# Will this change to a Trainium2 kernel pass its check?

The kernel runs 3 model parts in a row (ditxl, bertb, codegen350) on the 8 cores of one Trainium2 chip. It is written with Tile and Bass and kept as a source tree under src/, which a build step joins into one file. The check builds it, runs it in the instruction-level simulator with the race detector on, and compares the outputs with a reference. The source before the change passes.

## The change

~~~diff
--- a/src/bertb/config.py
+++ b/src/bertb/config.py
@@ -9,5 +9,5 @@
 B_V, B_O, G_A, B_A, B_DOWN, G_M, B_M, B_Q, B_K = 0, 6, 12, 18, 24, 30, 36, 42, 44
 C_GA, C_BA, C_UP, C_DOWN, ROWS = 46, 54, 62, 66, 74
 BROWS, WQKV, WO = 18, 20, 23
-WUP, WDN = (25, 26, 27, 28), (30, 31, 32, 33)
+WUP, WDN = (25, 26, 27, 28), (29, 30, 31, 32)
 
--- a/src/codegen350/config.py
+++ b/src/codegen350/config.py
@@ -5,5 +5,5 @@
 EPS = 1e-5
 PIECE = 24
 GROUP = 8
-KEYS = (34, 35, 24, 29)
+KEYS = (34, 35, 24, 33)
 
--- a/src/schedule.py
+++ b/src/schedule.py
@@ -75,14 +75,14 @@
     up.gelu(k, 1, 2, 3), up.gelu(k, 1, 3, 1), up.gelu(k, 1, 4, 2)
     ff.up(k), ff.residual(k)
     k.act.preload_act_table_set("natural_log_exp_and_others")
-    keys.turns(k, 3, (6, 7))
+    down.down(k, 1, 0, 2)
     ff.down(k)
-    keys.turned(k, k.pe, 5)
     ff.ln_start(k)
-    down.down(k, 1, 0, 2)
+    keys.turns(k, 3, (0, 3))
     ff.ln_end(k)
     cqkv.hand_over(k)
     k.pool.wait_ge(k.s.x_hand_c, exchange.RECV)
+    keys.turned(k, k.pe, 5)
     out.rows(k, 0)
     down.down(k, 1, 2, 7)
     rot.rotation(k, 5)
--- a/src/stream_order.py
+++ b/src/stream_order.py
@@ -18,11 +18,11 @@
     b.up(k, 2)
     wait(s.x_hand1, RECV)
     wait(s.op_pe, 10)
-    b.up(k, 3), g.keys(k, 3), b.down(k, 0)
+    b.up(k, 3), b.down(k, 0), b.down(k, 1)
     wait(s.x_bmix, RECV)
-    b.down(k, 1), b.down(k, 2)
+    b.down(k, 2)
     wait(s.rd_pe, 3)
-    b.down(k, 3), g.keys(k, 0)
+    b.down(k, 3), g.keys(k, 3), g.keys(k, 0)
     wait(s.bo_pe, 3)
     g.qkv(k)
     wait(s.up_pe, 10)
~~~

## Review

The change renumbers the loads of the four down slots (29 to 32 instead of 30 to 33), swaps KEYS slot 29 for 33, and reorders turns and turned in src/schedule.py. What does the current src/schedule.py place around these lines?

~~~text
$ cat -n src/schedule.py | sed -n '1,80p'
1	from concourse import mybir
2	from src.bertb import ff, qkv as bqkv
3	from src.bertb import heads as bheads
4	from src.bertb import oproj as boproj
5	from src.bertb import out as bout
6	from src.codegen350 import ff as cff
7	from src.codegen350 import keys, rot, scores
8	from src.codegen350 import qkv as cqkv
9	from src import stream_order as stream
10	from src.codegen350.load import COUNTS
11	from src.plan import FIRST, LOADED, SCORES, SECOND, SUM
12	from src.common import exchange, setup
13	from src.common.warm import warm
14	from src.ditxl import columns, down, heads, ln1, load, mod, oproj, out, own, qkv, up
15	BF, ACT = mybir.dt.bfloat16, mybir.ActivationFunctionType
16	def first_vectors(k):
17	    mod.silu(k)
18	    load.short_rows(k)
19	    columns.first_biases(k, 6)
20	    mod.first(k, 7)
21	    load.late_rows(k)
22	def start(k):
23	    k.act.preload_act_table_set("exp_and_others")
24	    setup.constants(k)
25	    load.early(k)
26	    qkv.fixed(k)
27	    mod.cond(k, 7)
28	    k.act.preload_act_table_set("natural_log_exp_and_others")
29	    ln1.ln1(k, lambda: first_vectors(k), lambda: mod.first_total(k, 7))
30	    mod.first_columns(k, 7)
31	    mod.apply_first(k)
32	def ditxl(k):
33	    heads.run(k)
34	    oproj.send_mix(k)
35	    mod.second_total(k, 4)
36	    own.own_rows(k, 4)
37	    bqkv.columns(k, 4)
38	    warm(k, 6, 4)
39	    oproj.project(k, 0), oproj.ln2_start(k, 0), oproj.ln2_end(k, 0), oproj.send_h2(k, 0)
40	    oproj.project(k, 1)
41	    up.up(k, 0)
42	    oproj.ln2_start(k, 1)
43	    up.up(k, 1)
44	    oproj.ln2_end(k, 1), oproj.send_h2(k, 1)
45	    k.act.preload_act_table(ACT.Gelu_apprx_tanh)
46	    up.up(k, 2)
47	    bqkv.fixed(k)
48	    down.residual(k, 0)
49	    down.down(k, 0, 0, 6)
50	    down.down(k, 0, 6, 9)
51	    down.total(k, 0, 0), bqkv.hand_over(k, 0)
52	    down.total(k, 0, 1), bqkv.hand_over(k, 1)
53	    for m in range(2):
54	        up.late(k, m, m + 1), up.gelu(k, 1, m, m + 1)
55	    k.act.preload_act_table_set("natural_log_exp_and_others")
56	def bertb(k):
57	    bqkv.products(k), bqkv.empty(k)
58	    bheads.run(k, lambda: (down.total(k, 0, 2), boproj.residual(k)))
59	    boproj.send_mix(k, 8)
60	    up.late(k, 2, 3)
61	    k.pe.wait_ge(k.s.up_act, 6)
62	    up.late(k, 3, 1)
63	    k.pe.wait_ge(k.s.at_mix, 8)
64	    keys.turns(k, 0, (0, 4, 5))
65	    keys.turned(k, k.pe, 3)
66	    boproj.project(k)
67	    k.pe.wait_ge(k.s.up_act, 7)
68	    up.late(k, 4, 2, 0, 4)
69	    boproj.ln_start(k)
70	    up.late(k, 4, 2, 4)
71	    boproj.ln_end(k)
72	    warm(k, 0, 6)
73	    rot.ranks(k), rot.masks(k)
74	    k.act.preload_act_table(ACT.Gelu_apprx_tanh)
75	    up.gelu(k, 1, 2, 3), up.gelu(k, 1, 3, 1), up.gelu(k, 1, 4, 2)
76	    ff.up(k), ff.residual(k)
77	    k.act.preload_act_table_set("natural_log_exp_and_others")
78	    keys.turns(k, 3, (6, 7))
79	    ff.down(k)
80	    keys.turned(k, k.pe, 5)
~~~

Lines 78 to 80 of src/schedule.py hold turns(k, 3, (6, 7)), ff.down and turned(k, k.pe, 5); line 64 holds turns(k, 0, (0, 4, 5)). What follows line 80?

~~~text
$ cat -n src/schedule.py | sed -n '80,130p'
80	    keys.turned(k, k.pe, 5)
81	    ff.ln_start(k)
82	    down.down(k, 1, 0, 2)
83	    ff.ln_end(k)
84	    cqkv.hand_over(k)
85	    k.pool.wait_ge(k.s.x_hand_c, exchange.RECV)
86	    out.rows(k, 0)
87	    down.down(k, 1, 2, 7)
88	    rot.rotation(k, 5)
89	    k.pe.wait_ge(k.s.bd_act, 5)
90	    k.pe.wait_ge(k.s.ro_act, 1)
91	    keys.turns(k, 5, (6, 7, 0))
92	    bout.rows(k, 3)
93	    keys.turned(k, k.pe, 8)
94	    down.residual(k, 1)
95	def codegen350(k):
96	    cqkv.ln_start(k)
97	    down.down(k, 1, 7, 8)
98	    cqkv.ln_end(k)
99	    k.pe.wait_ge(k.s.cl_act, 2)
100	    keys.turns(k, 8, (6, 7, 1))
101	    k.pe.wait_ge(k.s.cr_dve, rot.ROT)
102	    k.pe.wait_ge(k.s.ro_act, 2)
103	    keys.turned(k, k.pe, 11)
104	    cqkv.products(k)
105	    k.pe.wait_ge(k.s.br_act, 1)
106	    down.down(k, 1, 8, 9)
107	    keys.turns(k, 11, (6,))
108	def codegen350_scores(k):
109	    k.act.preload_act_table(ACT.Gelu_apprx_tanh)
110	    k.pe.wait_ge(k.s.dn_dve, 18)
111	    cff.up(k, 0, 2)
112	    keys.turned(k, k.pe, 12)
113	    scores.scores(k)
114	    cff.up(k, 2, 4), cff.gelu(k)
115	    k.act.preload_act_table_set("natural_log_exp_and_others")
116	    k.pe.wait_ge(k.s.cq_dve, 4)
117	    for p in range(3):
118	        down.total(k, 1, p)
119	    out.rows(k, 1)
120	def codegen350_end(k):
121	    scores.maximum(k)
122	    scores.exps(k)
123	    cff.share_start(k)
124	    cff.share_down(k, 0)
125	    k.pe.wait_ge(k.s.ro_act, 4)
126	    scores.values(k)
127	    cff.share_down(k, 1)
128	    cff.share(k)
129	def program(k):
130	    tc, nc, s, t = k.tc, k.nc, k.s, k.t
~~~

Lines 78 to 80 place the key turns before ff.down. What do keys.turns and keys.turned do with their last arguments, banks or counts?

~~~text
$ cat -n src/codegen350/keys.py | sed -n '1,60p'
1	from src.common.kernel import BF
2	from src.common.stream import RING
3	from src.codegen350 import config as c
4	GROUPS = c.B // c.GROUP
5	def tile(k, b):
6	    t = k.t
7	    return (t.c_k0, t.c_k1, t.c_k2, t.c_k3)[b // c.PIECE], b % c.PIECE
8	def key_t(k, b):
9	    v, i = tile(k, b)
10	    return v[:, i, :]
11	ORDER = (6, 7, 8, 9, 10, 11, 0, 1, 2, 3, 4, 5)
12	def turn(k, r, bank):
13	    s, pe, engine = k.s, k.pe, (k.act, k.dve)[r % 2]
14	    first = c.GROUP * ORDER[r]
15	    v, i = tile(k, first)
16	    if i == 0:
17	        n = c.KEYS[first // c.PIECE]
18	        pe.wait_ge(k.ring[n % RING], 16 * (n // RING + 1))
19	    ps = k.bank(bank, dt=BF)
20	    for b in range(c.GROUP):
21	        last = pe.transpose(ps[:, 128 * b : 128 * b + 128], v[:, i + b, :], k.t.ident[:])
22	    last.then_inc(s.ck_pe, 1)
23	    engine.wait_ge(s.ck_pe, r + 1)
24	    out, src = v[:, i : i + c.GROUP, :], ps.rearrange("p (b n) -> p b n", n=128)
25	    if engine is k.act:
26	        engine.copy(out, src).then_inc(s.ck_act, 1)
27	    else:
28	        engine.tensor_copy(out, src).then_inc(s.ck_dve, 1)
29	def turns(k, first, banks):
30	    for i, bank in enumerate(banks):
31	        turn(k, first + i, bank)
32	def turned(k, engine, n):
33	    engine.wait_ge(k.s.ck_act, (n + 1) // 2)
34	    engine.wait_ge(k.s.ck_dve, n // 2)
~~~

The last lines showed that turn 3 waits on ring[n % RING] for n = KEYS[3]; turns 3 and 4 use banks 6 and 7 before and 0 and 3 after the change. The diff moves g.keys(k, 3) and b.down calls in src/stream_order.py. What is the whole stream order, with its waits?

~~~text
$ cat -n src/stream_order.py | sed -n '1,60p'
1	from src.bertb import load as b
2	from src.codegen350 import load as g
3	from src.common.exchange import RECV
4	from src.ditxl import load as d
5	def stream(k):
6	    s, wait = k.s, k.sp.wait_ge
7	    d.first(k)
8	    d.rows(k)
9	    d.second(k)
10	    b.rows(k)
11	    b.first(k)
12	    g.rows(k)
13	    g.keys(k, 2)
14	    wait(s.x_mix0, RECV)
15	    b.up(k, 0), b.up(k, 1)
16	    wait(s.at_pv, 2)
17	    wait(s.x_h2_02, RECV)
18	    b.up(k, 2)
19	    wait(s.x_hand1, RECV)
20	    wait(s.op_pe, 10)
21	    b.up(k, 3), g.keys(k, 3), b.down(k, 0)
22	    wait(s.x_bmix, RECV)
23	    b.down(k, 1), b.down(k, 2)
24	    wait(s.rd_pe, 3)
25	    b.down(k, 3), g.keys(k, 0)
26	    wait(s.bo_pe, 3)
27	    g.qkv(k)
28	    wait(s.up_pe, 10)
29	    g.keys(k, 1)
30	    wait(s.bu_pe, 3)
31	    g.ff(k, 0)
32	    wait(s.x_hand_c, RECV)
33	    wait(s.bd_pe, 2)
34	    for i in range(4):
35	        g.values(k, i)
36	    g.ff(k, 1), g.out(k)
37	    wait(s.late_v, 96)
~~~

The ring numbers are issued in rising order with the new WDN and KEYS. The schedule shows ff.up, ff.residual, ff.down, ff.ln_start and ff.ln_end around the moved turns. Which banks and waits do these have in src/bertb/ff.py?

~~~text
$ cat -n src/bertb/ff.py | sed -n '1,80p'
1	from src.common.kernel import ACT, ALU
2	from src.common.norm_t import Norm, affine, center, copies, mean_pe, scaled, variance
3	from src.common.stream import RING
4	from src.bertb import config as c
5	UP, DOWN, STATS = (0, 3, 1), (4, 5), (6, 7)
6	PER = c.HC // 3
7	def up(k):
8	    t, s, pe, act = k.t, k.s, k.pe, k.act
9	    pe.wait_ge(s.rows_u, 16)
10	    at = lambda q, i: k.bank(UP[q])[:, c.L * i : c.L * i + c.L]
11	    for q in range(3):
12	        if q:
13	            pe.wait_ge(s.up_act, 7 + q)
14	        for i in range(PER):
15	            m = PER * q + i
16	            pe.matmul(at(q, i), t.b_up[:], t.ident[: c.HC, m : m + 1].to_broadcast([c.HC, c.L]), start=i == 0, stop=False, skip_group_check=True)
17	    for q in range(3):
18	        for i in range(PER):
19	            m = PER * q + i
20	            if m % 6 == 0:
21	                n = c.WUP[m // 6]
22	                w = (t.b_wup0, t.b_wup1, t.b_wup2, t.b_wup3)[m // 6]
23	                pe.wait_ge(k.ring[n % RING], 16 * (n // RING + 1))
24	            for j in range(c.KC):
25	                if m == 0:
26	                    pe.wait_ge(s.bo_dve, 7 + j)
27	                last = pe.matmul(at(q, i), w[:, j, 128 * (m % 6) : 128 * (m % 6) + 128], t.b_x1[:, j, :], start=False, stop=j == c.KC - 1, skip_group_check=True)
28	        last.then_inc(s.bu_pe, 1)
29	        act.wait_ge(s.bu_pe, q + 1)
30	        act.activation(t.b_hid[:, PER * q : PER * q + PER, :], k.bank(UP[q])[:, : PER * c.L].rearrange("p (m l) -> p m l", l=c.L), ACT.Gelu_apprx_tanh).then_inc(s.bu_act, 1)
31	def residual(k):
32	    t, s, dve = k.t, k.s, k.dve
33	    dve.wait_ge(s.bo_dve, 12)
34	    dve.tensor_tensor(t.b_x1b[:], t.b_x1[:], t.b_cols[:, c.B_DOWN : c.B_DOWN + 6].unsqueeze(2).to_broadcast([128, c.KC, c.L]), ALU.add).then_inc(s.bd_dve, 1)
35	def down(k):
36	    t, s, pe, dve = k.t, k.s, k.pe, k.dve
37	    for q in range(3):
38	        pe.wait_ge(s.bu_act, q + 1)
39	        for n in ((0, 1), (2,), (3,))[q]:
40	            n = c.WDN[n]
41	            pe.wait_ge(k.ring[n % RING], 16 * (n // RING + 1))
42	        for f in range(c.KC):
43	            out = k.bank(DOWN[f // 3])[:, c.L * (f % 3) : c.L * (f % 3) + c.L]
44	            for j in range(PER * q, PER * q + PER):
45	                w = (t.b_wdn0, t.b_wdn1, t.b_wdn2, t.b_wdn3)[j // 6]
46	                last = pe.matmul(out, w[:, j % 6, 128 * f : 128 * f + 128], t.b_hid[:, j, :], start=j == 0 and f % 3 == 0, stop=j == c.HC - 1, skip_group_check=True)
47	            if q == 2 and f % 3 == 2:
48	                last.then_inc(s.bd_pe, 1)
49	    dve.wait_ge(s.bd_dve, 1)
50	    for g in range(2):
51	        dve.wait_ge(s.bd_pe, g + 1)
52	        f = slice(3 * g, 3 * g + 3)
53	        out = k.bank(DOWN[g])[:, : 3 * c.L].rearrange("p (f l) -> p f l", l=c.L)
54	        dve.tensor_tensor(t.b_r[:, f, :], out, t.b_x1b[:, f, :], ALU.add).then_inc(s.bd_dve, 1)
55	def ln(k):
56	    t, s = k.t, k.s
57	    return Norm(t.b_r[:], t.b_rb[:], t.b_c[:], t.b_sq[:], t.b_rstd[:], t.b_t[:], t.eps5[:], c.D, STATS, (s.bd_pe, s.bd_dve, s.bd_act), {"pe": 2, "dve": 1, "act": 0})
58	def ln_start(k):
59	    m = ln(k)
60	    copies(k, m, 2), mean_pe(k, m, 2), center(k, m, 2)
61	def ln_end(k):
62	    m, t = ln(k), k.t
63	    variance(k, m, 2), scaled(k, m, 2), affine(k, m, 2, t.b_y[:], t.b_cols[:, c.G_M : c.G_M + 6], t.b_cols[:, c.B_M : c.B_M + 6])
~~~

The schedule shows down.down(k, 1, 0, 2) moving ahead of ff.down. Which bank, waits and counts does down.down have in src/ditxl/down.py?

~~~text
$ cat -n src/ditxl/down.py | sed -n '1,80p'
1	from src.common import exchange
2	from src.common.kernel import ALU
3	from src.common.stream import RING
4	from src.ditxl import config as c
5	BANKS = ((0, 4, 5), (1, 2, 3))
6	SUM_BANKS = ((6, 7, 6), (1, 2, 1))
7	def down(k, u, first, last_chunk):
8	    t, s, pe, dve = k.t, k.s, k.pe, k.dve
9	    if first == 0:
10	        if u == 0:
11	            for i in (c.WDN, c.WDN + 1):
12	                pe.wait_ge(k.ring[i % RING], 16 * (i // RING + 1))
13	            pe.wait_ge(s.op_act, 12)
14	        else:
15	            dve.wait_ge(s.sent_ff, 3 * exchange.SENT)
16	    for m in range(first, last_chunk):
17	        if m >= 3:
18	            pe.wait_ge(s.dn_dve, 9 * u + m - 2)
19	        ps = k.bank(BANKS[u][m % 3])[:, :384]
20	        for j, n in enumerate(c.CHUNKS):
21	            if m == 0:
22	                pe.wait_ge(s.up_act, 5 * u + j + 1)
23	            mm = pe.matmul(ps, t.d_wdn[:n, j, 128 * m : 128 * m + 128], t.d_hid[:n, j, :], start=j == 0, stop=j == 4)
24	        mm.then_inc(s.dn_pe, 1)
25	        dve.wait_ge(s.dn_pe, 9 * u + m + 1)
26	        dve.tensor_copy(t.d_part[:, :, m, :], ps.rearrange("p (s l) -> p s l", s=8)).then_inc(s.dn_dve, 1)
27	        if m % 3 == 2:
28	            p = m // 3
29	            k.pool.wait_ge(s.dn_dve, 9 * u + m + 1)
30	            f = slice(m - 2, m + 1)
31	            exchange.scatter(k, (t.d_pr0, t.d_pr1)[u][:, :, f, :], t.d_part[:, :, f, :], getattr(s, f"x_ff_{u}{p}"), "R p S m l -> S p R m l", s.sent_ff)
32	def residual(k, u):
33	    t, dve = k.t, k.dve
34	    dve.tensor_tensor(t.d_r[:, u], t.d_r[:, u], t.d_mbd[:].unsqueeze(2).to_broadcast([128, c.KC, c.L]), ALU.add).then_inc(k.s.rd_dve, 1)
35	def total(k, u, p):
36	    t, s, pe, dve = k.t, k.s, k.pe, k.dve
37	    ps = k.bank(SUM_BANKS[u][p])[:, : 3 * c.L]
38	    f = slice(3 * p, 3 * p + 3)
39	    pe.wait_ge(getattr(s, f"x_ff_{u}{p}"), exchange.RECV)
40	    if u == 0:
41	        pe.wait_ge(s.up_act, 5)
42	    else:
43	        pe.wait_ge(s.dn_dve, 18)
44	    if p == 2:
45	        pe.wait_ge(s.rd_dve, 10 * u + 4)
46	    for r in range(8):
47	        mm = pe.matmul(ps, t.ident[:], (t.d_pr0, t.d_pr1)[u][:, r, f, :], start=r == 0, stop=r == 7)
48	    mm.then_inc(s.rd_pe, 1)
49	    dve.wait_ge(s.rd_pe, 3 * u + p + 1)
50	    if p == 0:
51	        dve.wait_ge(s.rd_dve, 10 * u + 1)
52	    for m in range(3):
53	        j = 3 * p + m
54	        dve.scalar_tensor_tensor(t.d_y[:, u, j, :], ps[:, c.L * m : c.L * m + c.L], t.d_mod[:, 3, j : j + 1], t.d_r[:, u, j, :], ALU.mult, ALU.add).then_inc(s.rd_dve, 1)
~~~

The lines showed down u=1 m=0 writing bank 1 and UP[2] in ff.py line 5 as bank 1, read by act at line 30; PE in down.py waits there on up_act. ff.py line 30 increments bu_act and line 38 waits on it; is there any other place in src/ where bu_act is waited on, one that could order bank 1 before the moved down.down?

~~~text
$ grep -rnE 'bu_act|bu_pe' src
src/common/sems.py:9:    "rows_b rows_u bc_pe bc_dve bf_dve x_hand0 x_hand1 bq_pe bq_act bq_dve x_bmix bo_pe bo_dve bo_act bu_pe bu_act bd_pe bd_dve bd_act br_pe br_act x_y1_0"
src/stream_order.py:30:    wait(s.bu_pe, 3)
src/bertb/ff.py:28:        last.then_inc(s.bu_pe, 1)
src/bertb/ff.py:29:        act.wait_ge(s.bu_pe, q + 1)
src/bertb/ff.py:30:        act.activation(t.b_hid[:, PER * q : PER * q + PER, :], k.bank(UP[q])[:, : PER * c.L].rearrange("p (m l) -> p m l", l=c.L), ACT.Gelu_apprx_tanh).then_inc(s.bu_act, 1)
src/bertb/ff.py:38:        pe.wait_ge(s.bu_act, q + 1)
~~~

The grep shows ff.py line 38 as the lone pe wait on bu_act; no other orders bank 1. down.down with u=1 waits up_act 6 to 10 at line 22 of src/ditxl/down.py. Which act instructions of src/ditxl/up.py raise up_act, and from which banks do they read?

~~~text
$ cat -n src/ditxl/up.py | sed -n '1,50p'
1	from src.common import exchange
2	from src.common.kernel import ACT
3	from src.common.stream import RING
4	from src.ditxl import config as c
5	BANKS = (1, 2, 3, 6, 7)
6	def up(k, p):
7	    t, s, pe = k.t, k.s, k.pe
8	    if p == 0:
9	        pe.wait_ge(k.ring[c.WUP % RING], 16 * (c.WUP // RING + 1))
10	    pe.wait_ge(getattr(s, f"x_h2_0{p}"), exchange.RECV)
11	    for m, n in enumerate(c.CHUNKS):
12	        for j in range(3 * p, 3 * p + 3):
13	            last = pe.matmul(k.bank(BANKS[m])[:n, :384], t.d_wup[:, j, 128 * m : 128 * m + n], t.d_h2a0[:, :, j, :], start=j == 0, stop=j == c.KC - 1)
14	        if p == c.PIECES - 1:
15	            last.then_inc(s.up_pe, 1)
16	    if p == c.PIECES - 1:
17	        for m in range(5):
18	            gelu(k, 0, m, BANKS[m])
19	def gelu(k, u, m, bank):
20	    t, s, act, n = k.t, k.s, k.act, c.CHUNKS[m]
21	    act.wait_ge(s.up_pe, 5 * u + m + 1)
22	    act.activation(t.d_hid[:n, m, :], k.bank(bank)[:n, :384], ACT.Gelu_apprx_tanh, bias=t.d_cols[:n, c.B_UP + m : c.B_UP + m + 1]).then_inc(s.up_act, 1)
23	def late(k, m, bank, first=0, last_chunk=c.KC):
24	    t, s, pe, n = k.t, k.s, k.pe, c.CHUNKS[m]
25	    if m == 0:
26	        for p in range(c.PIECES):
27	            pe.wait_ge(getattr(s, f"x_h2_1{p}"), exchange.RECV)
28	        k.act.wait_ge(s.dn_pe, 9)
29	    for j in range(first, last_chunk):
30	        last = pe.matmul(k.bank(bank)[:n, :384], t.d_wup[:, j, 128 * m : 128 * m + n], t.d_h2a1[:, :, j, :], start=j == 0, stop=j == c.KC - 1)
31	    if last_chunk == c.KC:
32	        last.then_inc(s.up_pe, 1)
~~~

Values of sizes L, HC and KC decide the bank columns used. How do the config files set these?

~~~text
$ grep -rnE '^[A-Z_0-9, ]*\b(L|HC|KC|M|CHUNKS|B|T)\b[A-Z_0-9, ]* = ' src
src/ditxl/config.py:1:D, T, E, FF = 1152, 768, 72, 4608
src/ditxl/config.py:2:KC = 9
src/ditxl/config.py:7:CHUNKS = [128, 128, 128, 128, 64]
src/ditxl/config.py:8:L = 48
src/bertb/config.py:1:D, T, E, FF = 768, 384, 64, 3072
src/bertb/config.py:2:KC, NT, L = 6, 3, 48
src/bertb/config.py:6:HC = 24
src/codegen350/config.py:1:D, B, E = 1024, 96, 64
src/codegen350/config.py:2:KC, XC = 8, 6
~~~

src/schedule.py line 129 begins program. How does it wrap the phases?

~~~text
$ cat -n src/schedule.py | sed -n '129,170p'
129	def program(k):
130	    tc, nc, s, t = k.tc, k.nc, k.s, k.t
131	    k.y0 = [nc.dram_tensor(f"y0_rows{u}", [384, 1152], BF) for u in range(2)]
132	    k.y1 = nc.dram_tensor("y1_rows", [384, 768], BF)
133	    def store(*pairs):
134	        for arm in tc.SwitchCoreId([mybir.EngineType.SP], n=128):
135	            if arm.logical % 8 == 0:
136	                for out, src in pairs:
137	                    nc.sync.dma_start(out, src)
138	    used = lambda names: [v[:] for n, v in vars(t).items() if n in names]
139	    first = {(s.enda, 1): used(FIRST) + [k.psum[:]], (s.got0, 1): [k.y0[0][:, :], k.y1[:, :]]}
140	    for n, tensors in LOADED.items():
141	        first[getattr(s, n), COUNTS[n]] = used(tensors)
142	    with tc.tile_critical(name="layers", done=first):
143	        stream.stream(k)
144	        start(k)
145	        ditxl(k)
146	        bertb(k)
147	        codegen350(k)
148	        k.dve.wait_ge(s.ck_act, 6)
149	        k.dve.wait_ge(s.cq_act, 2)
150	        k.dve.memset(t.c_nm[:], 0.0).then_inc(s.enda, 1)
151	        exchange.wait_rank0(k.sp, [s.x_y0_0], 1, s.sent0, s.own0)
152	        exchange.wait_rank0(k.sp, [s.x_y1_0], 1, s.sent1, s.own1)
153	        k.sp.nop().then_inc(s.got0, 1)
154	    store((k.outs[0][384:768, :], k.y0[0][:, :]), (k.outs[1][:, :], k.y1[:, :]))
155	    with tc.tile_critical(name="scores", done={(s.end1, 1): used(SCORES) + [k.psum[:]], (s.got1, 1): [k.y0[1][:, :]]}):
156	        codegen350_scores(k)
157	        k.dve.wait_ge(s.cf_act, 4)
158	        k.dve.memset(t.c_nm[:], 0.0).then_inc(s.end1, 1)
159	        exchange.wait_rank0(k.sp, [s.x_y0_1], 1, s.sent2, s.own2)
160	        k.sp.nop().then_inc(s.got1, 1)
161	    store((k.outs[0][0:384, :], k.y0[1][:, :]))
162	    with tc.tile_critical(name="codegen350", done={(s.end, 1): used(SECOND) + [k.psum[:]]}):
163	        codegen350_end(k)
164	        k.dve.memset(t.c_nm[:], 0.0).then_inc(s.end, 1)
165	    with tc.tile_critical(name="sum", done={(s.end2, 1): used(SUM) + [k.psum[:]]}):
166	        cff.finish(k)
167	        k.sp.wait_ge(s.x_out, exchange.RECV)
168	        k.sp.nop().then_inc(s.end2, 1)
169	        k.pool.wait_ge(s.sent, 10 * exchange.SENT)
170	        k.pool.wait_ge(s.sent_h2, 6 * exchange.SENT)
~~~

The tile_critical block at src/schedule.py lines 142 to 153 holds the phases up to codegen350(k); later blocks hold the rest. Which lines of docs describe tile_critical?

~~~text
$ grep -rnE tile_critical docs
(library or docs, not printed)
~~~

The documentation grep pointed to 02-tile.md line 118: between the instructions in a tile_critical body, Tile puts no waits of its own. The dve wait at down.py line 15 now comes earlier. Which lines of src/ raise or wait on sent_ff and dn_pe, so that a cycle can be excluded?

~~~text
$ grep -rnE 'sent_ff|dn_pe|SENT\b|RECV =' src
src/ditxl/down.py:15:            dve.wait_ge(s.sent_ff, 3 * exchange.SENT)
src/ditxl/down.py:24:        mm.then_inc(s.dn_pe, 1)
src/ditxl/down.py:25:        dve.wait_ge(s.dn_pe, 9 * u + m + 1)
src/ditxl/down.py:31:            exchange.scatter(k, (t.d_pr0, t.d_pr1)[u][:, :, f, :], t.d_part[:, :, f, :], getattr(s, f"x_ff_{u}{p}"), "R p S m l -> S p R m l", s.sent_ff)
src/ditxl/up.py:28:        k.act.wait_ge(s.dn_pe, 9)
src/ditxl/oproj.py:58:            k.pool.wait_ge(s.sent_h2, exchange.SENT * p)
src/schedule.py:169:        k.pool.wait_ge(s.sent, 10 * exchange.SENT)
src/schedule.py:170:        k.pool.wait_ge(s.sent_h2, 6 * exchange.SENT)
src/schedule.py:171:        k.pool.wait_ge(s.sent_ff, 6 * exchange.SENT)
src/common/exchange.py:2:RECV = 16
src/common/exchange.py:3:SENT = 16
src/common/sems.py:4:    "x_mix0 x_mix1 op_pe op_dve op_act x_h2_00 x_h2_01 x_h2_02 x_h2_10 x_h2_11 x_h2_12 up_pe up_act dn_pe dn_dve "
src/common/sems.py:14:NAMES = ["su_pool", "su_fix", "enda", "got0", "end1", "got1", "end", "end2", "late_q", "late_u", "late_f", "late_v", "sent", "sent_h2", "sent_ff", "sent0", "own0", "sent1", "own1", "sent2", "own2", "at_pe", "at_max", "at_row", "at_exp", "at_pv", "at_mix", *DITXL, *BERTB, *CODEGEN350, *STREAM]
~~~

The sent_ff grep shows the dve wait in down.py line 15 is met by the u=0 scatters. Bank 1 stays unguarded: ff.py line 30 reads it, and down.py line 23 overwrites it. Does the check report that pair?

## Verdict

1. The change moves down.down(k, 1, 0, 2) ahead of ff.down, turns 3 and 4 to banks 0 and 3 after ff.ln_start, and renumbers the ring loads.
2. Ring: stream_order.py issues 28 to 34 in rising order, and keys.py line 17 and ff.py line 40 read the new numbers. c_k3 loads later, and turn 3 waits for its ring. Closed.
3. Turn banks 0 and 3 are UP[0] and UP[1]; ff.down makes pe wait for bu_act 3 first (ff.py line 38). out.rows and down m=2 follow turned. Closed.
4. Blocking: pe and dve both take down.down before ff.down now, and sent_ff comes from the earlier u=0 scatters. No cycle found.
5. Bank 1: ff.up q=2 fills UP[2], bank 1, columns 0 to 383 (8 x 48), and act reads it in the gelu at ff.py line 30. down m=0 writes bank 1, columns 0 to 383. Formerly pe waited for bu_act 3 in ff.down first. Now it waits only on up_act 6 to 10 (down.py line 22), raised by act before that gelu. bu_act is waited on only at ff.py line 38, now later, and Tile adds no wait between instructions of the tile_critical body. Nothing orders the write after the read, so this fires as a data race.

Forecast: data race.

## The check

~~~text
tile_stack_ditxl_bertb_codegen350.py: 43 modules, 1842 lines
E   concourse.bass_interp.WorkerRaceCondition: Worker process crashed during simulation: 1 (exit code 1), 2 (exit code 1), 3 (exit code 1), 4 (exit code 1), 5 (exit code 1), 6 (exit code 1), 7 (exit code 1), 8 (exit code 1)
E   Worker 1 raised bass_rust.PsumBankConflict: PSUM bank conflict (core 0): Activation READ(banks) and the earlier PE WRITE(banks) both use PSUM bank 1, partitions 0-31, and nothing orders them: the earlier instruction is PE instruction #1165 and engine Activation is only synchronized with PE instructions through #1163. Two engines may not access one 2048-byte PSUM bank within the same 32-partition quadrant at the same time, reads included and whether or not their bytes overlap (here partitions 0-127 on PE and 0-127 on Activation): the bank is one single-ported RAM per partition and the hardware does not arbitrate. On trn2 the NEFF runs to completion and NRT reports TRAINIUM_NC_ERROR_TYPE_PSUM_COLLISION (NRT_EXEC_COMPLETED_WITH_ERR, code 1004), a colliding read can return corrupted data and a colliding Activation or DVE write is mostly dropped; measured for every pairing of a PE write, an Activation read or write and a DVE read or write in one block, clean across quadrants and across banks. Order the two with a semaphore wait, or put them on different banks. (neuron-cc's scheduler f
E   Prior Instruction I-3817 :  PE Matmult wait:S[up_act]>=7 out=[dt.float32@banks_set+512:[[4096, 128], [1, 384]]] in=[dt.bfloat16@timed_kernel/d_hid_156_set+384:[[1920, 128], [1, 384]], dt.bfloat16@timed_kernel/d_wdn_172_set+1152:[[5760, 128], [1, 128]]] start_tensor_calc=False stop_tensor_calc=False tile_size=(128, 128) tile_position=(0, 0)  layer=timed_kernel
E   Current Instruction I-3809 : ACT Activation wait:S[bu_pe]>=3 out=[dt.bfloat16@timed_kernel/b_hid_177_set+768:[[1152, 128], [1, 384]]] in=[dt.float32@banks_set+512:[[4096, 128], [1, 384]], 0, 1, 0] func=ActivationFunctionType.Gelu_apprx_tanh  update:S[bu_act]++1 layer=timed_kernel
E   Prior WRITE AP: PhysicalAccessPattern(ap=[[4096, 128], [1, 384]], offset=512, dtype=dt.float32, dynamic_ap_info=None, memref='banks', memsetref='banks_set', shape_register=None, bass_ap=None)
E   Current READ AP: PhysicalAccessPattern(ap=[[4096, 128], [1, 384]], offset=512, dtype=dt.float32, dynamic_ap_info=None, memref='banks', memsetref='banks_set', shape_register=None, bass_ap=None)
E   Prior Instruction Traceback:
E     File "test_sim_stack_ditxl_bertb_codegen350.py", line 1161, in test_tile_stack_ditxl_bertb_codegen350
E       _rtest()
E     File "test_sim_stack_ditxl_bertb_codegen350.py", line 867, in test_tile_stack_ditxl_bertb_codegen350
E       _ret = tile_stack_ditxl_bertb_codegen350_kernel(tc, ins, outs)
E     File "src/main.py:27, in tile_stack_ditxl_bertb_codegen350_kernel
E       schedule__program(k)
E     File "src/schedule.py:146, in schedule__program
E       schedule__bertb(k)
E     File "src/schedule.py:78, in schedule__bertb
E       ditxl_down__down(k, 1, 0, 2)
E     File "src/ditxl/down.py:23, in ditxl_down__down
E       mm = pe.matmul(ps, t.d_wdn[:n, j, 128 * m : 128 * m + 128], t.d_hid[:n, j, :], start=j == 0, stop=j == 4)
E   Current Instruction Traceback:
E     File "test_sim_stack_ditxl_bertb_codegen350.py", line 1161, in test_tile_stack_ditxl_bertb_codegen350
E       _rtest()
E     File "test_sim_stack_ditxl_bertb_codegen350.py", line 867, in test_tile_stack_ditxl_bertb_codegen350
E       _ret = tile_stack_ditxl_bertb_codegen350_kernel(tc, ins, outs)
E     File "src/main.py:27, in tile_stack_ditxl_bertb_codegen350_kernel
E       schedule__program(k)
E     File "src/schedule.py:146, in schedule__program
E       schedule__bertb(k)
E     File "src/schedule.py:76, in schedule__bertb
E       bertb_ff__up(k), bertb_ff__residual(k)
E     File "src/bertb/ff.py:30, in bertb_ff__up
E       act.activation(t.b_hid[:, bertb_ff__PER * q : bertb_ff__PER * q + bertb_ff__PER, :], k.bank(bertb_ff__UP[q])[:, : bertb_ff__PER * bertb_config__L].rearrange("p (m l) -> p m l", l=bertb_config__L), common_kernel__ACT.Gelu_apprx_tanh).then_inc(s.bu_act, 1)
E   (The other workers' errors are in this exception's `raised`, and on stderr.)
1 failed
~~~

## Finding the cause

Yes: the check names bank 1, the ff.py line 30 gelu against the down.py line 23 matmul. A free bank for UP[2] would keep the overlap. Which banks does src/bertb/oproj.py use, and who reads 6 and 7 last before ff.up?

~~~text
$ cat -n src/bertb/oproj.py | sed -n '1,60p'
1	from src.common import exchange
2	from src.common.kernel import ALU, BF
3	from src.common.norm_t import Norm, affine, center, copies, mean_pe, scaled, variance
4	from src.common.stream import RING
5	from src.bertb import config as c
6	TURN, GROUP, STATS = 0, (4, 5), (6, 7)
7	def residual(k):
8	    t, s, dve = k.t, k.s, k.dve
9	    dve.wait_ge(s.rd_dve, 7)
10	    dve.wait_ge(s.bc_dve, 1)
11	    dve.tensor_tensor(t.b_xb[:], t.d_y[:, 0, : c.KC, :], t.b_cols[:, c.B_O : c.B_O + 6].unsqueeze(2).to_broadcast([128, c.KC, c.L]), ALU.add).then_inc(s.bo_dve, 1)
12	def send_mix(k, at_mix):
13	    k.pool.wait_ge(k.s.at_mix, at_mix)
14	    exchange.scatter(k, k.t.b_mr[:], k.t.b_mix[:], k.s.x_bmix, "R (S b) i f -> S (i b) R f")
15	def project(k):
16	    t, s, pe, dve = k.t, k.s, k.pe, k.dve
17	    ps = k.bank(TURN, dt=BF)[:, : c.KC * c.L].rearrange("p (f l) -> p f l", l=c.L)
18	    pe.wait_ge(s.x_bmix, exchange.RECV)
19	    for f in range(c.KC):
20	        last = pe.transpose(ps[:, f, :], t.b_mr[:, f, :], t.ident[: c.L, : c.L])
21	    last.then_inc(s.bo_pe, 1)
22	    dve.wait_ge(s.bo_pe, 1)
23	    dve.tensor_tensor(t.b_mT[:], ps, t.b_cols[:, c.B_V : c.B_V + 6].unsqueeze(2).to_broadcast([128, c.KC, c.L]), ALU.add).then_inc(s.bo_dve, 1)
24	    pe.wait_ge(k.ring[c.WO % RING], 16 * (c.WO // RING + 1))
25	    pe.wait_ge(s.bo_dve, 2)
26	    for g in range(2):
27	        out = k.bank(GROUP[g])[:, : 3 * c.L]
28	        for m in range(3):
29	            f = 3 * g + m
30	            for j in range(c.KC):
31	                last = pe.matmul(out[:, c.L * m : c.L * m + c.L], t.b_wo[:, j, 128 * f : 128 * f + 128], t.b_mT[:, j, :], start=j == 0, stop=j == c.KC - 1)
32	        last.then_inc(s.bo_pe, 1)
33	        dve.wait_ge(s.bo_pe, 2 + g)
34	        f = slice(3 * g, 3 * g + 3)
35	        dve.tensor_tensor(t.b_r[:, f, :], out.rearrange("p (f l) -> p f l", l=c.L), t.b_xb[:, f, :], ALU.add).then_inc(s.bo_dve, 1)
36	def ln(k):
37	    t, s = k.t, k.s
38	    return Norm(t.b_r[:], t.b_rb[:], t.b_c[:], t.b_sq[:], t.b_rstd[:], t.b_t[:], t.eps5[:], c.D, STATS, (s.bo_pe, s.bo_dve, s.bo_act), {"pe": 3, "dve": 2, "act": 0})
39	def ln_start(k):
40	    m = ln(k)
41	    copies(k, m, 2), mean_pe(k, m, 2), center(k, m, 2)
42	def ln_end(k):
43	    m, t = ln(k), k.t
44	    variance(k, m, 2), scaled(k, m, 2), affine(k, m, 2, t.b_x1[:], t.b_cols[:, c.G_A : c.G_A + 6], t.b_cols[:, c.B_A : c.B_A + 6])
~~~

Which bank calls does src/codegen350 hold, the rot functions called before ff.up included?

~~~text
$ grep -rnE 'bank\(|BANK' src/codegen350
src/codegen350/ff.py:7:    ps = k.bank(HID)[:, : 4 * c.B].rearrange("p (m b) -> p m b", m=4)
src/codegen350/ff.py:17:    ps = k.bank(HID)[:, : 4 * c.B].rearrange("p (m b) -> p m b", m=4)
src/codegen350/ff.py:25:        o, at = k.bank(SHARE[a])[: c.B, :], slice(512 * a, 512 * a + 512)
src/codegen350/ff.py:30:    o, at = k.bank(SHARE[a])[: c.B, :], slice(512 * a, 512 * a + 512)
src/codegen350/ff.py:38:        o, at = k.bank(SHARE[a])[: c.B, :], slice(512 * a, 512 * a + 512)
src/codegen350/ff.py:43:    act.copy(t.c_part[:, :512], k.bank(SHARE[0])[: c.B, :]).then_inc(s.cf_act, 1)
src/codegen350/ff.py:45:    dve.tensor_copy(t.c_part[:, 512:], k.bank(SHARE[1])[: c.B, :]).then_inc(s.cf_dve, 1)
src/codegen350/ff.py:51:    ps = k.bank(SUM)[: c.B, :128]
src/codegen350/scores.py:6:    return k.bank(bank)[:, : 4 * c.B].rearrange("p (i b) -> p i b", i=4)
src/codegen350/scores.py:20:    tp = k.bank(TURN, dt=BF)[: c.B, :256].rearrange("b (r n) -> b r n", r=2)
src/codegen350/scores.py:21:    own = k.bank(SELF)[: c.B, :2]
src/codegen350/scores.py:34:    row = k.bank(ROW)[0:1, : 2 * c.B].rearrange("p (h b) -> p h b", h=2)
src/codegen350/scores.py:43:    ps, sp = four(k, S), k.bank(SP)[:, : 2 * c.B]
src/codegen350/scores.py:57:    den = k.bank(DEN)[:, : 2 * c.B].rearrange("p (h b) -> p h b", h=2)
src/codegen350/rot.py:26:    ps = k.bank(bank)[:, 0:2]
src/codegen350/qkv.py:5:BANKS = {"q": 0, "k": 4, "v": 5, "qr": 1, "kr": 2}
src/codegen350/qkv.py:29:        ps = k.bank(BANKS[n])[:, : c.B]
src/codegen350/qkv.py:39:        act.copy(t.c_v[:, h, :], k.bank(BANKS["v"])[64 * h : 64 * h + 64, : c.B]).then_inc(s.cq_act, 1)
src/codegen350/qkv.py:40:    qr = k.bank(BANKS["qr"])[:, : 4 * c.B].rearrange("p (i b) -> p i b", i=4)
src/codegen350/qkv.py:41:    kr = k.bank(BANKS["kr"])[:, : 2 * c.B].rearrange("p (h b) -> p h b", h=2)
src/codegen350/qkv.py:43:    dve.tensor_copy(t.c_q[:], k.bank(BANKS["q"])[:, : c.B]).then_inc(s.cq_dve, 1)
src/codegen350/qkv.py:49:    dve.tensor_copy(t.c_k[:], k.bank(BANKS["k"])[:, : c.B]).then_inc(s.cq_dve, 1)
src/codegen350/keys.py:19:    ps = k.bank(bank, dt=BF)
~~~

Which lines of src/bertb make bank calls or name bank numbers?

~~~text
$ grep -rnE 'bank\(|BANK|STATS|UP, DOWN' src/bertb
src/bertb/ff.py:5:UP, DOWN, STATS = (0, 3, 1), (4, 5), (6, 7)
src/bertb/ff.py:10:    at = lambda q, i: k.bank(UP[q])[:, c.L * i : c.L * i + c.L]
src/bertb/ff.py:30:        act.activation(t.b_hid[:, PER * q : PER * q + PER, :], k.bank(UP[q])[:, : PER * c.L].rearrange("p (m l) -> p m l", l=c.L), ACT.Gelu_apprx_tanh).then_inc(s.bu_act, 1)
src/bertb/ff.py:43:            out = k.bank(DOWN[f // 3])[:, c.L * (f % 3) : c.L * (f % 3) + c.L]
src/bertb/ff.py:53:        out = k.bank(DOWN[g])[:, : 3 * c.L].rearrange("p (f l) -> p f l", l=c.L)
src/bertb/ff.py:57:    return Norm(t.b_r[:], t.b_rb[:], t.b_c[:], t.b_sq[:], t.b_rstd[:], t.b_t[:], t.eps5[:], c.D, STATS, (s.bd_pe, s.bd_dve, s.bd_act), {"pe": 2, "dve": 1, "act": 0})
src/bertb/qkv.py:6:BANKS = (0, 4, 5)
src/bertb/qkv.py:13:    ps = k.bank(bank, dt=BF)[:, : c.ROWS]
src/bertb/qkv.py:40:            ps = k.bank(BANKS[i])[:, : c.T]
src/bertb/qkv.py:49:    ps = [k.bank(b)[:, : c.T] for b in BANKS]
src/bertb/qkv.py:65:    ps = k.bank(BANKS[2], dt=BF)[:, : c.T]
src/bertb/heads.py:6:O_BANKS = (6, 7)
src/bertb/heads.py:9:    a = attn.Heads(c.NT, c.E, c.AUG, c.SCALE, qkv.BANKS, O_BANKS, (t.b_qT0, t.b_qT1), (t.b_kT0, t.b_kT1), t.b_vA, t.b_pT, t.b_nmax, t.b_rec, t.b_mix, BASE)
src/bertb/out.py:7:    ps = k.bank(bank, dt=BF)[: c.L, : c.D]
src/bertb/oproj.py:6:TURN, GROUP, STATS = 0, (4, 5), (6, 7)
src/bertb/oproj.py:17:    ps = k.bank(TURN, dt=BF)[:, : c.KC * c.L].rearrange("p (f l) -> p f l", l=c.L)
src/bertb/oproj.py:27:        out = k.bank(GROUP[g])[:, : 3 * c.L]
src/bertb/oproj.py:38:    return Norm(t.b_r[:], t.b_rb[:], t.b_c[:], t.b_sq[:], t.b_rstd[:], t.b_t[:], t.eps5[:], c.D, STATS, (s.bo_pe, s.bo_dve, s.bo_act), {"pe": 3, "dve": 2, "act": 0})
~~~

Whether rot.ranks and rot.masks touch PSUM before ff.up is open. Which pe calls does src/codegen350/rot.py hold, and with what bank?

~~~text
$ grep -rnE 'def |bank|pe\.|psum' src/codegen350/rot.py
3:def ranks(k):
9:def masks(k):
16:def rotation(k, bank):
25:    pe.wait_ge(s.cr_dve, 18)
26:    ps = k.bank(bank)[:, 0:2]
28:        last = pe.matmul(ps[:, i : i + 1], t.c_row[:, i, :], t.c_one[:], start=True, stop=True)
~~~

src/codegen350/rot.py uses a bank only in rotation, after ff.up; src/bertb/oproj.py has STATS 6 and 7. Before ff.up, bank 6 was last read by dve in center, which pe follows through variance. Does the check pass with UP[2] on bank 6?

The message names PSUM bank 1: the act gelu of ff.py line 30, waiting for bu_pe 3, reads it, while the pe matmul of down.py line 23 writes it and nothing orders the two. UP[2] is bank 1 and down u=1 m=0 also uses bank 1. Before the change ff.down stood between them, and its wait for bu_act 3 at ff.py line 38 held pe back. The changed src/schedule.py line 78 puts down.down(k, 1, 0, 2) first, and its up_act waits are met by earlier gelus. Bank 6 is free for UP[2]: the dve center of boproj reads it before the act Square, which pe awaits in variance (norm_t.py lines 26 to 31), and the mean_pe of ff.ln writes it after ff.down has waited for bu_act 3.

~~~diff
--- a/src/bertb/ff.py
+++ b/src/bertb/ff.py
@@ -2,7 +2,7 @@
 from src.common.norm_t import Norm, affine, center, copies, mean_pe, scaled, variance
 from src.common.stream import RING
 from src.bertb import config as c
-UP, DOWN, STATS = (0, 3, 1), (4, 5), (6, 7)
+UP, DOWN, STATS = (0, 3, 6), (4, 5), (6, 7)
 PER = c.HC // 3
 def up(k):
     t, s, pe, act = k.t, k.s, k.pe, k.act
~~~

The check likely passes: the third gelu reads bank 6 while down m=0 and m=1 write banks 1 and 2, whose earlier gelus pe has awaited through up_act 9 and 10. The overlap of down.down with the gelus stays.

~~~text
tile_stack_ditxl_bertb_codegen350.py: 43 modules, 1842 lines
Relative error of output 0 in the simulator: 2.491e-03
Relative error of output 1 in the simulator: 5.698e-03
Relative error of output 2 in the simulator: 7.306e-03
1 passed
~~~

## Why

The change puts down.down(k, 1, 0, 2) ahead of ff.down in src/schedule.py. The third gelu of ff.up (src/bertb/ff.py line 30) reads PSUM bank 1, UP[2], on act; down.down with u=1, m=0 writes bank 1 from pe (src/ditxl/down.py line 23). Before the change, pe first passed the wait for bu_act 3 in ff.down (ff.py line 38). Afterwards only its up_act waits stand there, met by earlier gelus. The changed kernel stopped with a PsumBankConflict on bank 1 naming those two instructions. With UP[2] on bank 6 and nothing else altered, the check passed.

To carry away: for the third gelu of ff.up and the first matmul of down.down with u=1, one shared bank failed without the bu_act 3 wait between them; that wait, or separate banks, held.

Read before the verdict: src/schedule.py:1-80, src/schedule.py:80-130, src/codegen350/keys.py:1-60, src/stream_order.py:1-60, src/bertb/ff.py:1-80, src/ditxl/down.py:1-80, src/ditxl/up.py:1-50, src/schedule.py:129-170.
